# Will this change to a Trainium2 kernel pass its check?

The kernel runs 3 model parts in a row (jina, sd15, granite350) on the 8 cores of one Trainium2 chip. It is written with Tile and Bass and kept as a source tree under src/, which a build step joins into one file. The check builds it, runs it in the instruction-level simulator with the race detector on, and compares the outputs with a reference. The source before the change passes.

## The change

~~~diff
--- a/src/granite/run.py
+++ b/src/granite/run.py
@@ -1,9 +1,11 @@
 from src.common import exchange
 from src.common.exchange import HALF, ONE, send
 from src.common.steps import hands, steps
-from src.granite import attend as gattend, ffn as gffn, qkv as gqkv
-def attention(k):
+from src.granite import attend as gattend, ffn as gffn, loads as gloads, qkv as gqkv
+def attention(k, parted):
     port, w = k.port, hands(k)
+    k.stream.hold(port["gx"].here())
+    gloads.output(k, parted)
     steps(gqkv.project(k, port["gx"].here()), w(7))
     steps(gqkv.rotate(k), w(6), w(2))
     gqkv.new_values(k)
--- a/src/jina/run.py
+++ b/src/jina/run.py
@@ -17,9 +17,7 @@
     loads.later(k)
     loads.last(k)
     s.w_in = {}
-    sloads.take(k, ("g_a", "b_a", "wk", "wq", "wv", "wo", "g_c", "b_c"))
-    sloads.biases(k)
-    sloads.take(k, ("wcq", "wco", "g_m", "b_m"))
+    sloads.take(k, ("g_a", "b_a", "wk", "wq", "wv"))
     consts.warm(k, 9)
 def project(k):
     j = k.j
@@ -61,7 +59,10 @@
     sloads.take(k, ("mem", "wck", "wcv"), (j.q_in, j.k_in, j.v_in))
     k.stream.hold(port["jm2"].here())
     gone = attended + tuple(port[f"jm{t}"].gone() for t in range(3))
-    gloads.cache(k, "k", range(6), gone)
+    sloads.take(k, ("wo", "g_c", "b_c"))
+    sloads.biases(k)
+    sloads.take(k, ("wcq", "wco", "g_m", "b_m"))
+    gloads.cache(k, "k", range(2), gone)
     proj.turned(k, 0, row[0])
     row[2] = proj.project(k, 2, k.acc.take(k.pe))
     proj.moments(k, row[1])
@@ -85,7 +86,7 @@
     send(k, port["sx"], HALF, first.moves_rows(k))
     k.stream.hold(port["js0"].here())
     sloads.take(k, ("wgate", "wup", "wdown"))
-    gloads.cache(k, "k", (6, 7), gone)
+    gloads.cache(k, "k", range(2, 5), gone)
     k.nc.scalar.preload_act_table_set(EXP)
     raised = last(k)
     ffn.down(k, 1)
--- a/src/schedule.py
+++ b/src/schedule.py
@@ -27,8 +27,8 @@
         with section(k, "layers"):
             jrun.start(k)
             free = jrun.jina(k, jrun.project(k))
-            crossed = srun.sd15(k, *free)
-            grun.attention(k)
+            crossed, parted = srun.sd15(k, *free)
+            grun.attention(k, parted)
         for i in range(2):
             deliver(k, f"y{i}", (k.port["grm"], k.port[f"y{i}"]), getattr(k, f"y{i}"), outs[i])
         with section(k, "granite"):
--- a/src/sd15/run.py
+++ b/src/sd15/run.py
@@ -7,9 +7,9 @@
 def sd15(k, attended, projected, raised):
     j, s, port, w = k.j, k.s, k.port, hands(k)
     k.stream.hold(port["sh"].here())
+    gloads.turns(k, attended)
+    gloads.cache(k, "k", range(5, 8), attended)
     gloads.cache(k, "v", range(4), projected)
-    gloads.projections(k, attended)
-    gloads.turns(k, attended)
     turned = first.turned(k, port["sh"].here())
     send(k, port["y0"], ONE, finish.moves_rows(k, (0,), j.jy0), (port["sx"].here(),), senders=8)
     sloads.spread(k, "g_c", "b_c")
@@ -23,9 +23,8 @@
     sattend.memory(k)
     keys.turn(k, attended, 0)
     k.stream.hold(port["srm"].here())
+    gloads.projections(k, attended)
     gloads.cache(k, "v", range(4, 8), projected)
-    for n in ("gate", "up"):
-        gloads.ffn(k, n, raised)
     sloads.spread(k, "g_m", "b_m")
     steps(output.output(k, port["srm"], s.srm, s.swo, "sd15_b_o", s.sx, (s.sg_c, [s.gc_in]), (s.sb_c, [s.bc_in]), (port["sx"].here(), s.w_in["wo"], s.w_in["b_o"])),
           w(5), w(5), lambda: keys.turn(k, attended, 1, 2))
@@ -38,8 +37,9 @@
     keys.rotation(k)
     keys.gain(k)
     k.stream.hold(port["src"].here())
+    for n in ("gate", "up"):
+        gloads.ffn(k, n, raised)
     gloads.ffn(k, "down", parted)
-    gloads.output(k, parted)
     steps(output.output(k, port["src"], s.src, s.swco, "sd15_b_co", s.sx2, (s.sg_m, [s.gm_in]), (s.sb_m, [s.bm_in]), (s.x2_in, s.w_in["wco"], s.w_in["b_co"])),
           w(5), w(5), lambda: (k.nc.scalar.preload_act_table_set(GELU), w(3)()))
     crossed = last(k)
@@ -51,5 +51,5 @@
     send(k, port["gx"], HALF, sffn.moves_odd(k), odd)
     send(k, port["y1"], ONE, sffn.moves_rows(k), rows, senders=8)
     keys.turn(k, attended, 4, 5, 6, 7)
-    return crossed
+    return crossed, parted
 
~~~

## Review

The diff moves the calls gloads.cache, gloads.projections, gloads.ffn and gloads.output between holds of the stream. Which files define or call these loaders, and where are the stream and its hold defined?

~~~text
$ grep -rnE 'gloads\.|def (cache|turns|projections|ffn|output|take|biases|hold|later|last|spread)\b|stream\b.*=|import.*loads' src
src/schedule.py:25:        k.stream = Stream(k)
src/common/stream.py:15:    def hold(self, *ticks):
src/common/order.py:35:    def take(self, *lanes):
src/common/consts.py:42:                ticks.append(k.stream.load(k.flat[row : row + r, : (b - a) // r], src[a:b].rearrange("(r c) -> r c", r=r), (k.flat_clear,), lane))
src/common/steps.py:7:def last(k):
src/jina/run.py:4:from src.granite import config as gconfig, loads as gloads
src/jina/run.py:5:from src.jina import attend, config, ffn, finish, loads, proj, qkv
src/jina/run.py:6:from src.sd15 import config as sconfig, first, loads as sloads
src/jina/run.py:64:    gloads.cache(k, "k", range(6), gone)
src/jina/run.py:88:    gloads.cache(k, "k", (6, 7), gone)
src/jina/loads.py:14:    def take(name):
src/jina/loads.py:35:def later(k):
src/jina/loads.py:43:def last(k):
src/sd15/output.py:5:def output(k, port, mix, weight, name, res, gain, shift, ready):
src/sd15/run.py:4:from src.granite import keys, loads as gloads
src/sd15/run.py:6:from src.sd15 import attend as sattend, ffn as sffn, first, loads as sloads, output
src/sd15/run.py:10:    gloads.cache(k, "v", range(4), projected)
src/sd15/run.py:11:    gloads.projections(k, attended)
src/sd15/run.py:12:    gloads.turns(k, attended)
src/sd15/run.py:26:    gloads.cache(k, "v", range(4, 8), projected)
src/sd15/run.py:28:        gloads.ffn(k, n, raised)
src/sd15/run.py:41:    gloads.ffn(k, "down", parted)
src/sd15/run.py:42:    gloads.output(k, parted)
src/sd15/loads.py:3:def take(k, names, after=()):
src/sd15/loads.py:8:            s.w_in[n] = k.stream.load(out, rows(ins[full]), after=after)
src/sd15/loads.py:10:            s.w_in[n] = k.stream.load(out, ins[full][:, :], after=after)
src/sd15/loads.py:13:def biases(k):
src/sd15/loads.py:16:def spread(k, *names):
src/granite/ffn.py:7:def output(k, arrived, after):
src/granite/loads.py:3:def cache(k, n, pieces, after):
src/granite/loads.py:8:def turns(k, after):
src/granite/loads.py:9:    k.g.in_["cs"] = [k.stream.load(k.g.gcs[:, i, :], k.ins[f"granite350_{n}"][0, :].partition_broadcast(64), after=after) for i, n in enumerate(("cos", "sin"))]
src/granite/loads.py:10:def projections(k, after):
src/granite/loads.py:13:def output(k, after):
src/granite/loads.py:17:def ffn(k, name, after):
src/granite/loads.py:18:    k.g.in_[name] = k.stream.load(getattr(k.g, f"gw{name}"), rows(k.ins[f"granite350_w_{name}"]), after=after)
~~~

The grep showed cache, turns, projections, output and ffn defined at src/granite/loads.py lines 3 to 18, and hold at src/common/stream.py line 15. Which tiles does each loader write, and what does the after argument guard?

~~~text
$ cat -n src/granite/loads.py | sed -n '1,30p'
1	from src.common.base import rows
2	from src.granite.config import E
3	def cache(k, n, pieces, after):
4	    g, st = k.g, k.stream
5	    src = k.ins[f"granite350_{n}_past"][:, 0].rearrange("(t i w) (p s) e -> t s w p i e", t=2, w=2, s=2)
6	    for t, s, w in ((i // 4, i // 2 % 2, i % 2) for i in pieces):
7	        g.in_.setdefault(n, []).append(st.load(getattr(g, f"g{n}c")[:, 16 * t : 16 * t + 16, s, E * w : E * w + E], src[t, s, w], after=after))
8	def turns(k, after):
9	    k.g.in_["cs"] = [k.stream.load(k.g.gcs[:, i, :], k.ins[f"granite350_{n}"][0, :].partition_broadcast(64), after=after) for i, n in enumerate(("cos", "sin"))]
10	def projections(k, after):
11	    g, st = k.g, k.stream
12	    g.in_["qkv"] = [st.load(g.gwqkv[:, :, a:b], rows(k.ins[f"granite350_w_{n}"]), after=after) for n, a, b in (("q", 0, 256), ("k", 256, 320), ("v", 320, 384))]
13	def output(k, after):
14	    g, st = k.g, k.stream
15	    g.in_["o"] = st.load(g.gwo, rows(k.ins["granite350_w_o"]), after=after)
16	    g.in_["g_m"] = st.load(g.gg_m, k.ins["granite350_g_m"][:].partition_broadcast(64), after=after)
17	def ffn(k, name, after):
18	    k.g.in_[name] = k.stream.load(getattr(k.g, f"gw{name}"), rows(k.ins[f"granite350_w_{name}"]), after=after)
~~~

The grep placed hold at src/common/stream.py line 15. How does the stream order its loads, on which queue and lanes, and what does hold add to the loads after it?

~~~text
$ cat -n src/common/stream.py | sed -n '1,50p'
1	DEPTH = 24
2	class Stream:
3	    def __init__(self, k):
4	        self.k, self.n = k, 0
5	        self.sems = [k.tc.alloc_semaphore(f"load_{i}") for i in range(DEPTH)]
6	        self.count = [0] * DEPTH
7	    def _turn(self, lane, after):
8	        i = self.n % DEPTH
9	        self.n += 1
10	        lane.wait(*after)
11	        if self.count[i]:
12	            lane.wait((self.sems[i], self.count[i]))
13	        self.count[i] += 16
14	        return self.sems[i], self.count[i]
15	    def hold(self, *ticks):
16	        self.k.sp.wait(*ticks)
17	    def load(self, out, in_, after=(), lane=None):
18	        lane = lane or self.k.sp
19	        sem, n = self._turn(lane, after)
20	        lane.eng.dma_start(out=out, in_=in_).then_inc(sem, 16)
21	        return sem, n
22	    def load_by_rank(self, out, source, after=()):
23	        sem, n = self._turn(self.k.sp, after)
24	        for arm in self.k.nc.sync.switch_core_id(n=128):
25	            self.k.nc.sync.dma_start(out=out, in_=source(arm.logical % 8)).then_inc(sem, 16)
26	        return sem, n
~~~

The stream waits the after ticks on one lane (k.sp by default), reuses 24 semaphores in turn, and hold makes k.sp wait. The loaders write gkc, gvc, gcs, gwqkv, gwo, gg_m and the ffn weights. From the diff of src/jina/run.py: which ticks make gone and attended, and who waits on the moved sd15 loads?

~~~text
$ cat -n src/jina/run.py | sed -n '1,80p'
1	from src.common import consts, norm
2	from src.common.exchange import HALF, send
3	from src.common.steps import EXP, GELU, hands, last, steps
4	from src.granite import config as gconfig, loads as gloads
5	from src.jina import attend, config, ffn, finish, loads, proj, qkv
6	from src.sd15 import config as sconfig, first, loads as sloads
7	def start(k):
8	    j, s = k.j, k.s
9	    k.nc.scalar.preload_act_table_set(EXP)
10	    consts.build(k)
11	    consts.clear_rows(k, j.jposk)
12	    loads.early(k)
13	    consts.clear_rows(k, j.jg_a, j.jb_a, j.jg_m, j.jb_m, s.sg_a, s.sb_a, s.sg_c, s.sb_c, s.sg_m, s.sb_m)
14	    consts.build_rest(k)
15	    loads.small(k)
16	    k.vectors = consts.vectors(k, config.VECTORS + sconfig.VECTORS + gconfig.VECTORS, 64)
17	    loads.later(k)
18	    loads.last(k)
19	    s.w_in = {}
20	    sloads.take(k, ("g_a", "b_a", "wk", "wq", "wv", "wo", "g_c", "b_c"))
21	    sloads.biases(k)
22	    sloads.take(k, ("wcq", "wco", "g_m", "b_m"))
23	    consts.warm(k, 9)
24	def project(k):
25	    j = k.j
26	    qkv.tile(k, 0)
27	    consts.warm(k, 16)
28	    qkv.tile(k, 1)
29	    qkv.tile(k, 2)
30	    consts.warm(k, 8)
31	    qkv.values(k, 0)
32	    qkv.values(k, 1)
33	    qkv.values(k, 2)
34	    consts.turn_vectors(k, k.first_vectors)
35	    qkv.prepare(k)
36	    qkv.keys(k, 0)
37	    qkv.tile(k, 3)
38	    qkv.tile(k, 4)
39	    qkv.values(k, 3)
40	    attend.positions(k)
41	    gaps = [attend.gaps(k, 0)]
42	    j.made = [attend.bias(k, gaps[0], hd) for hd in range(3)]
43	    qkv.tile(k, 5)
44	    qkv.values(k, 4)
45	    qkv.keys(k, 1)
46	    qkv.queries(k, 0, config.OWN)
47	    gaps += [attend.gaps(k, t) for t in (1, 2)]
48	    return gaps
49	def jina(k, gaps):
50	    j, s, port, w = k.j, k.s, k.port, hands(k)
51	    row = {}
52	    def rest():
53	        consts.turn_vectors(k, k.vectors)
54	        j.ga_in, j.ba_in = (consts.spread_row(k, getattr(j, f"j{n}"), j.w_in[n]) for n in ("g_a", "b_a"))
55	    attend.pipeline(k, gaps, j.made, [lambda: (qkv.values(k, 5), w(6)()), *[w(5)] * 7, lambda: (w(5)(), rest()),
56	                                      w(4), lambda: row.update({0: proj.project(k, 0, k.acc.take(k.pe))}), w(2)])
57	    attended = last(k)
58	    proj.moments(k, row[0])
59	    proj.norm_here(k, 0, row[0])
60	    row[1] = proj.project(k, 1, k.acc.take(k.pe))
61	    sloads.take(k, ("mem", "wck", "wcv"), (j.q_in, j.k_in, j.v_in))
62	    k.stream.hold(port["jm2"].here())
63	    gone = attended + tuple(port[f"jm{t}"].gone() for t in range(3))
64	    gloads.cache(k, "k", range(6), gone)
65	    proj.turned(k, 0, row[0])
66	    row[2] = proj.project(k, 2, k.acc.take(k.pe))
67	    proj.moments(k, row[1])
68	    proj.root_apart(k, row[1], norm.inverse_root)
69	    proj.norm_apart(k, 1, row[1])
70	    k.nc.scalar.preload_act_table_set(GELU)
71	    proj.moments(k, row[2])
72	    steps(ffn.up(k, (0,)))
73	    ffn.down(k, 0)
74	    proj.root_apart(k, row[2], norm.inverse_root_by_dve)
75	    proj.norm_apart(k, 2, row[2])
76	    projected = (k.pe.sem, k.pe.n), (k.pool.sem, k.pool.n)
77	    proj.turned(k, 1, row[1])
78	    w(6)()
79	    j.gm_in, j.bm_in = (consts.spread_row(k, getattr(j, f"j{n}"), j.w_in[n]) for n in ("g_m", "b_m"))
80	    sloads.spread(k, "g_a", "b_a")
~~~

The lines gave gone as attended plus the three jm gone ticks, and the k loads on sp after a hold of jm2. From the diff hunk at line 85: what does jina return as attended, projected and raised, and which steps precede the loads under js0?

~~~text
$ cat -n src/jina/run.py | sed -n '80,130p'
80	    sloads.spread(k, "g_a", "b_a")
81	    others = ffn.up(k, (1, 2))
82	    more = lambda n: lambda: [next(others, None) for _ in range(n)]
83	    steps(finish.tiles(k, (0,), j.jy0, norm.inverse_root_by_dve), lambda: (proj.turned(k, 2, row[2], (k.act, k.act)), more(1)()), more(1), more(1))
84	    steps(first.normed(k, j.y_in), more(1), more(3))
85	    send(k, port["sx"], HALF, first.moves_rows(k))
86	    k.stream.hold(port["js0"].here())
87	    sloads.take(k, ("wgate", "wup", "wdown"))
88	    gloads.cache(k, "k", (6, 7), gone)
89	    k.nc.scalar.preload_act_table_set(EXP)
90	    raised = last(k)
91	    ffn.down(k, 1)
92	    return gone, (*j.x1T_in[2], *projected), raised
~~~

Jina returns gone as the first value, so attended in sd15 carries the jm gone ticks. From the diff, wo, g_c, b_c, the biases, wcq, wco, g_m and b_m move behind the jm2 hold. Which tiles do take and biases write, and what does spread require of them?

~~~text
$ cat -n src/sd15/loads.py | sed -n '1,30p'
1	from src.common.base import rows
2	from src.common.consts import load_bias, load_row, spread_row
3	def take(k, names, after=()):
4	    s, ins = k.s, k.ins
5	    for n in names:
6	        out, full = getattr(s, f"s{n}"), f"sd15_{n if n[0] != 'w' else 'w_' + n[1:]}"
7	        if n[0] == "w":
8	            s.w_in[n] = k.stream.load(out, rows(ins[full]), after=after)
9	        elif n == "mem":
10	            s.w_in[n] = k.stream.load(out, ins[full][:, :], after=after)
11	        else:
12	            s.w_in[n] = load_row(k, out, full, after)
13	def biases(k):
14	    for n in ("b_o", "b_co", "b_down"):
15	        k.s.w_in[n] = load_bias(k, f"sd15_{n}")
16	def spread(k, *names):
17	    s = k.s
18	    for n in names:
19	        setattr(s, n.replace("_", "") + "_in", spread_row(k, getattr(s, f"s{n}"), s.w_in[n]))
~~~

Take writes each s-prefixed tile with the given after ticks, and the moved rows and biases go through load_row and load_bias of consts; what those two write is not shown yet. From the four hunks of src/sd15/run.py: what are parted, the order of holds around the moved loads, and which steps read the keys first?

~~~text
$ cat -n src/sd15/run.py | sed -n '1,56p'
1	from src.common import norm
2	from src.common.exchange import HALF, ONE, send
3	from src.common.steps import EXP, GELU, hands, last, steps
4	from src.granite import keys, loads as gloads
5	from src.jina import ffn as jffn, finish
6	from src.sd15 import attend as sattend, ffn as sffn, first, loads as sloads, output
7	def sd15(k, attended, projected, raised):
8	    j, s, port, w = k.j, k.s, k.port, hands(k)
9	    k.stream.hold(port["sh"].here())
10	    gloads.cache(k, "v", range(4), projected)
11	    gloads.projections(k, attended)
12	    gloads.turns(k, attended)
13	    turned = first.turned(k, port["sh"].here())
14	    send(k, port["y0"], ONE, finish.moves_rows(k, (0,), j.jy0), (port["sx"].here(),), senders=8)
15	    sloads.spread(k, "g_c", "b_c")
16	    w(4)()
17	    kT = sattend.keys(k, (*turned, s.w_in["wk"]))
18	    qT = sattend.queries(k, s.swq, (*turned, s.w_in["wq"]))
19	    v = sattend.values(k, (*turned, s.w_in["wv"]))
20	    w(2)()
21	    steps(sattend.attend(k, port["srm"], s.skT, lambda r: s.sv[:, r, :], 256, (kT, qT, v), s.smix, s.srm), None, lambda: jffn.down(k, 2))
22	    parted = last(k) + tuple(port[f"js{t}"].gone() for t in range(3))
23	    sattend.memory(k)
24	    keys.turn(k, attended, 0)
25	    k.stream.hold(port["srm"].here())
26	    gloads.cache(k, "v", range(4, 8), projected)
27	    for n in ("gate", "up"):
28	        gloads.ffn(k, n, raised)
29	    sloads.spread(k, "g_m", "b_m")
30	    steps(output.output(k, port["srm"], s.srm, s.swo, "sd15_b_o", s.sx, (s.sg_c, [s.gc_in]), (s.sb_c, [s.bc_in]), (port["sx"].here(), s.w_in["wo"], s.w_in["b_o"])),
31	          w(5), w(5), lambda: keys.turn(k, attended, 1, 2))
32	    qT = sattend.queries(k, s.swcq, (*s.hT_in, s.w_in["wcq"]))
33	    w(3)()
34	    steps(sattend.attend(k, port["src"], s.skTm, lambda r: s.svm, 128, (qT, s.mem_in), s.smixc, s.src), w(8))
35	    steps(finish.tiles(k, (1, 2), j.jy12, norm.inverse_root))
36	    send(k, port["y0"], ONE, finish.moves_rows(k, (1, 2), j.jy12), (j.y_in,), senders=8)
37	    keys.turn(k, attended, 3)
38	    keys.rotation(k)
39	    keys.gain(k)
40	    k.stream.hold(port["src"].here())
41	    gloads.ffn(k, "down", parted)
42	    gloads.output(k, parted)
43	    steps(output.output(k, port["src"], s.src, s.swco, "sd15_b_co", s.sx2, (s.sg_m, [s.gm_in]), (s.sb_m, [s.bm_in]), (s.x2_in, s.w_in["wco"], s.w_in["b_co"])),
44	          w(5), w(5), lambda: (k.nc.scalar.preload_act_table_set(GELU), w(3)()))
45	    crossed = last(k)
46	    keys.clear_queries(k, crossed)
47	    steps(sffn.up(k))
48	    k.nc.scalar.preload_act_table_set(EXP)
49	    sffn.down(k)
50	    odd, rows = sffn.total(k, port["srs"].here())
51	    send(k, port["gx"], HALF, sffn.moves_odd(k), odd)
52	    send(k, port["y1"], ONE, sffn.moves_rows(k), rows, senders=8)
53	    keys.turn(k, attended, 4, 5, 6, 7)
54	    return crossed
~~~

The run lines show parted is the last engine ticks after sd15 self attention plus the js gone ticks, and gate and up now load behind the src hold and gwo and gg_m behind gx. Where are gkc, gvc, gcs, gwqkv, gwo, gg_m, gwgate, gwup and gwdown placed and read, beside wo, wco and wcq?

~~~text
$ grep -rnE 'gkc|gvc|gcs|gwqkv|gwo|gg_m|gwgate|gwup|gwdown|"swo|"swco|"wcq|in_\["|\bplan\b|arena' src
src/schedule.py:3:from src.common.arena import Arena
src/schedule.py:7:from src.granite import plan as gplan, run as grun
src/schedule.py:8:from src.jina import plan as jplan, run as jrun
src/schedule.py:9:from src.sd15 import plan as splan, run as srun
src/schedule.py:14:        k.arena = Arena(k, stack)
src/schedule.py:15:        for space, plan in ((k, consts.PLAN), (k.j, jplan.PLAN), (k.s, splan.PLAN), (k.g, gplan.PLAN)):
src/schedule.py:16:            k.arena.fill(space, plan)
src/schedule.py:17:        k.arena.banks(k)
src/schedule.py:23:            k.arena.rows(k, i, out.shape)
src/common/section.py:12:    k.arena.named()
src/common/section.py:17:        done[fin, len(k.lanes)] = k.arena.named()
src/common/arena.py:21:        stack.enter_context(k.nc.sbuf_tensor("arena", [128, SIZE // 4], F32))
src/common/arena.py:36:    def fill(self, space, plan):
src/common/arena.py:37:        for zone, name, shape, dtype in plan:
src/jina/run.py:22:    sloads.take(k, ("wcq", "wco", "g_m", "b_m"))
src/sd15/plan.py:8:    ("sd", "swq", [128, KT, W], BF), ("sd", "swk", [128, KT, W], BF), ("sd", "swv", [128, KT, W], BF), ("sd", "swo", [128, KT, D], BF),
src/sd15/plan.py:9:    ("sd", "swcq", [128, KT, W], BF), ("sd", "swco", [128, KT, D], BF),
src/sd15/run.py:32:    qT = sattend.queries(k, s.swcq, (*s.hT_in, s.w_in["wcq"]))
src/build.py:3:The modules import each other as usual, by full path: "from src.common.arena import place", "from src.common import arena".
src/granite/plan.py:6:    ("gcache", "gkc", [128, PAIRS, 2, 2 * E], BF), ("gval", "gvc", [128, PAIRS, 2, 2 * E], BF),
src/granite/plan.py:7:    ("gcache", "gcs", [N, 2, 32], BF), ("gcache", "grot", [N, 2, 2, 32], F32), ("gcache", "gwqkv", [128, KT, 384], BF),
src/granite/plan.py:14:    ("gffn", "gwgate", [128, KT, 128 * FM], BF), ("gffn", "gwup", [128, KT, 128 * FM], BF), ("gffn", "ghn", [N, D], BF),
src/granite/plan.py:15:    ("gffn", "gwdown", [128, FM, D], BF), ("gffn", None, 4096, None), ("gffn", "gwo", [128, KT, D], BF), ("gffn", "gg_m", [N, D], BF),
src/granite/ffn.py:11:    k.pe.wait(arrived, g.in_["o"])
src/granite/ffn.py:12:    done = [k.pe.mark(product(k, acc.ap[:N, b, :], [(g.grm[:, c, :], g.gwo[:, c, lo:hi]) for c in range(KT)])) for b, (lo, hi) in enumerate(HALVES)]
src/granite/ffn.py:24:    k.dve.wait(root, g.in_["g_m"])
src/granite/ffn.py:25:    ticks = [k.dve.mark(nc.vector.scalar_tensor_tensor(out=g.ghn[:, lo:hi], in0=g.gx2[:, lo:hi], scalar=st.ap[:N, 15:16], in1=g.gg_m[:, lo:hi],
src/granite/ffn.py:36:    k.pe.wait(g.in_["gate"], g.in_["up"], *g.h2_in)
src/granite/ffn.py:37:    for c, w in ((0, g.gwgate), (1, g.gwup)):
src/granite/ffn.py:53:    k.pe.wait(g.in_["down"], *hidden)
src/granite/ffn.py:54:    done = [k.pe.mark(product(k, acc.ap[:N, b, :], [(g.ghid[:, m, :], g.gwdown[:, m, lo:hi]) for m in range(FM)])) for b, (lo, hi) in enumerate(HALVES)]
src/granite/loads.py:9:    k.g.in_["cs"] = [k.stream.load(k.g.gcs[:, i, :], k.ins[f"granite350_{n}"][0, :].partition_broadcast(64), after=after) for i, n in enumerate(("cos", "sin"))]
src/granite/loads.py:12:    g.in_["qkv"] = [st.load(g.gwqkv[:, :, a:b], rows(k.ins[f"granite350_w_{n}"]), after=after) for n, a, b in (("q", 0, 256), ("k", 256, 320), ("v", 320, 384))]
src/granite/loads.py:15:    g.in_["o"] = st.load(g.gwo, rows(k.ins["granite350_w_o"]), after=after)
src/granite/loads.py:16:    g.in_["g_m"] = st.load(g.gg_m, k.ins["granite350_g_m"][:].partition_broadcast(64), after=after)
src/granite/attend.py:36:        k.pe.wait(*g.in_["v"][4 * t : 4 * t + 4], *g.weights_in[t])
src/granite/attend.py:41:                nc.tensor.matmul(out, lhsT=g.gvc[:, 16 * t + i, s, :], rhs=g.gpT[:, t, s, c : c + 8], start=s == 0, stop=False)
src/granite/qkv.py:30:    g.qkv, g.qkv_slot = k.pe.mark(product(k, mm.ap[:N, :384], [(g.gxT[:, c % 5, :], g.gwqkv[:, c, :]) for c in range(KT)])), mm
src/granite/keys.py:7:    k.pe.wait(*g.in_["k"][4 * (i // 4) : 4 * (i // 4) + 4], k.ident_in)
src/granite/keys.py:10:            mm = nc.tensor.transpose(tr.bf[:, 256 * a + 128 * s : 256 * a + 128 * s + 128], g.gkc[:, 4 * i + a, s, :], k.ident)
(46 lines in all)
~~~

The grep shows zones: sd for swo, swcq and swco, gcache for gkc, gcs and gwqkv, gval for gvc, gffn for gwgate to gg_m; keys.py line 7 waits on four k pieces per half. From the Arena named by schedule.py: where does each zone begin and end, and which zones overlap?

~~~text
$ cat -n src/common/arena.py | sed -n '1,60p'
1	from contextlib import ExitStack
2	from concourse import mybir
3	from src.common.base import BF, F32, Space
4	from src.common.order import Ring
5	ZONES = {
6	    "keep": (0, 28928),
7	    "att": (28928, 43200),
8	    "pro": (72128, 16896),
9	    "ffn": (89024, 54336),
10	    "short": (143360, 20736),
11	    "sd": (164096, 47104),
12	    "gcache": (28928, 43200), "gval": (72128, 16896), "gffn": (89024, 54336),
13	    "sact": (143360, 13824), "sfirst": (157184, 6912), "slate": (157184, 6912),
14	    "gturn": (164096, 16512), "gact": (180608, 11200),
15	}
16	SIZE = 212736
17	class Arena:
18	    def __init__(self, k, stack: ExitStack):
19	        self.nc, self.tensors, self.dram = k.nc, [], []
20	        self.base = -(-k.nc.sbuf_base // 32) * 32
21	        stack.enter_context(k.nc.sbuf_tensor("arena", [128, SIZE // 4], F32))
22	        self.used = {z: 0 for z in ZONES}
23	        self.psum = stack.enter_context(k.nc.psum_tensor("banks", [128, 8, 512], F32))
24	        k.tensors["psum"] = self.psum
25	    def place(self, space, zone, name, shape, dtype):
26	        first, size = ZONES[zone]
27	        at = self.used[zone]
28	        n = mybir.dt.size(dtype)
29	        for d in shape[1:]:
30	            n *= d
31	        self.used[zone] = at + -(-n // 32) * 32
32	        assert self.used[zone] <= size, f"zone {zone} is full at {name}: {self.used[zone]}"
33	        t = self.nc.alloc_sbuf_tensor_at(name, list(shape), dtype, offset=self.base + first + at)
34	        self.tensors.append(t)
35	        space.tensors[name] = t
36	    def fill(self, space, plan):
37	        for zone, name, shape, dtype in plan:
38	            if name is None:
39	                self.used[zone] += shape
40	            else:
41	                self.place(space, zone, name, shape, dtype)
42	    def named(self):
43	        names, Space.named = Space.named, set()
44	        return [t[:] for t in [*self.tensors, self.psum, *self.dram] if t.name in names]
45	    def rows(self, k, i, shape):
46	        t = self.nc.dram_tensor(f"rows_{i}", list(shape), BF)
47	        self.dram.append(t)
48	        k.tensors[f"y{i}"] = t
49	    def banks(self, k):
50	        one = Ring(k, "psum", lambda p: [p[:, i, :] for i in range(4)])
51	        k.tr, k.mm = one.part(0, 1), one.part(2, 3)
52	        k.acc = Ring(k, "psum", lambda p: [p[:, 4:6, :], p[:, 6:8, :]])
~~~

Arena lines place gcache on att (28928), gval on pro and gffn on ffn, while gturn and gact begin inside sd at 164096 and 180608. Hazard: turns now precede the projected wait, as k pieces 5 to 7 still do. From the gplan grep hits, at which offsets do gkc, gcs, grot, gwqkv and the gffn tiles lie?

~~~text
$ cat -n src/granite/plan.py | sed -n '1,24p'
1	from src.common.base import BF, F32
2	from src.common.order import Ring, split
3	from src.granite.config import D, E, FM, KT, N, PAIRS, S, X
4	PLAN = (
5	    ("keep", "gx", [N, X], BF), ("keep", "grm", [128, KT, N], BF), ("keep", "grs", [N, D], BF),
6	    ("gcache", "gkc", [128, PAIRS, 2, 2 * E], BF), ("gval", "gvc", [128, PAIRS, 2, 2 * E], BF),
7	    ("gcache", "gcs", [N, 2, 32], BF), ("gcache", "grot", [N, 2, 2, 32], F32), ("gcache", "gwqkv", [128, KT, 384], BF),
8	    ("gcache", "gkT", [128, PAIRS, S + 2], BF), ("gcache", "gt1", [N, 5, 2, 32], F32), ("gcache", "gt2", [N, 5, 2, 32], F32),
9	    ("gact", "gqb", [128, 2, 16, 128], BF), ("gact", "gxT", [128, 5, N], BF), ("gact", "gvn", [N, E], BF), ("gact", "gvx", [128, 2, 128], BF),
10	    ("gact", "gst", [128, 2, 8], F32), ("gact", "gp", [128, 2, S + 2], BF),
11	    ("gturn", "gxn", [N, X], BF), ("gturn", "gqd", [N, 5, 2, E], BF), ("gturn", "gpT", [128, 2, 2, 128], BF), ("gturn", "gdn", [128, 2, 128], BF),
12	    ("gturn", "gmix", [128, 2, N], BF), ("gturn", "gact", [128, 2, 128], F32), ("gturn", "ghid", [128, FM, N], BF),
13	    ("gturn", "gx2", [N, D], F32), ("gturn", "gpart", [N, D], BF), ("gturn", "gy", [16, D], BF), ("gturn", "gh2T", [128, KT, N], BF),
14	    ("gffn", "gwgate", [128, KT, 128 * FM], BF), ("gffn", "gwup", [128, KT, 128 * FM], BF), ("gffn", "ghn", [N, D], BF),
15	    ("gffn", "gwdown", [128, FM, D], BF), ("gffn", None, 4096, None), ("gffn", "gwo", [128, KT, D], BF), ("gffn", "gg_m", [N, D], BF),
16	)
17	def rings(k):
18	    g = k.g
19	    g.in_ = {}
20	    g.st, g.p, g.act = (Ring(g, n, split(2)) for n in ("gst", "gp", "gact"))
21	    g.weights_in = [None] * 2
~~~

In gcache the order is gkc, gcs, grot, gwqkv, gkT, so gcs starts right behind gkc; the gffn zone holds gwgate, gwup, ghn, gwdown, a gap of 4096, gwo and gg_m. From jplan in schedule.py: which Jina tiles lie in att under gkc and gcs, and which in ffn and sd?

~~~text
$ cat -n src/jina/plan.py | sed -n '1,30p'
1	from src.common.base import BF, F32
2	from src.common.order import Ring, split
3	from src.jina.config import D, FM, KT, OWN, T
4	PLAN = (
5	    ("keep", "jrm", [128, 3, 6, 128], BF), ("keep", "jrs", [128, 3, D], BF),
6	    ("short", "jx_other", [128, 3, D], BF), ("short", "jxT", [128, KT, T], BF),
7	    ("short", "jwq", [128, KT, 192], BF), ("short", "jwk", [128, KT, 192], BF), ("short", "jwv", [128, KT, 192], BF),
8	    ("att", "jkT", [128, 2, T], BF), ("att", "jqT", [128, 2, OWN], BF), ("att", "jv", [128, 6, 192], BF),
9	    ("att", "jposk", [128, T], F32), ("att", "jposq", [128, 3], F32), ("att", "jslope", [128, 4], BF), ("att", "jslopef", [128, 4], F32),
10	    ("att", "jgap", [128, 3, T], F32), ("att", "jbias", [128, 3, T], F32), ("att", "js", [128, 2, T], F32),
11	    ("att", "jp", [128, 2, T], BF), ("att", "jpT", [128, 2, 6, 128], BF), ("att", "jst", [128, 4, 4], F32),
12	    ("att", "jmix", [128, 2, 192], BF), ("att", "jmab", [128, 3, 128], BF), ("att", "jmc", [64, 3, 128], BF),
13	    ("pro", "jx", [128, 3, D], BF), ("pro", "jwo", [128, 6, D], BF), ("pro", "jg_a", [128, D], BF), ("pro", "jb_a", [128, D], BF),
14	    ("ffn", "jwgate", [128, KT, 128 * FM], BF), ("ffn", "jwup", [128, KT, 128 * FM], BF), ("ffn", "jwdown", [128, FM, D], BF),
15	    ("ffn", "jg_m", [64, D], BF), ("ffn", "jb_m", [64, D], BF),
16	    ("ffn", "jx1", [128, 3, D], BF), ("ffn", "jx1T", [128, KT, OWN], BF),
17	    ("ffn", "jhid", [128, FM, OWN], BF), ("ffn", "jg", [128, 2, 256], F32),
18	    ("ffn", "jpart", [128, 3, D], BF), ("ffn", "jy0", [32, D], BF), ("ffn", "jy12", [64, D], BF),
19	)
20	def rings(k):
21	    j = k.j
22	    j.bias, j.s, j.p, j.pT = (Ring(j, n, split(c)) for n, c in (("jbias", 3), ("js", 2), ("jp", 2), ("jpT", 2)))
23	    j.st, j.gact = Ring(j, "jst", split(4)), Ring(j, "jg", split(2))
24	    j.mix, j.gap = Ring(j, "jmix", split(2)), Ring(j, "jgap", split(3))
25	    j.xT_in, j.x1T_in, j.hid_in = [None] * 6, [None] * 3, [None] * 3
~~~

With T taken as 768 and D as 768 (likely, fits att's 43200), jgap spans att bytes 10080 to 19296, so gcs at 16384 to 16512 overlays jgap slot 2; sd holds no Jina tile here. Open: rows and biases. From the consts import in src/sd15/loads.py: on which lane and into which tiles do load_row, load_bias and clear_rows write?

~~~text
$ cat -n src/common/consts.py | sed -n '1,80p'
1	from concourse.masks import make_identity
2	from src.common.base import ALU, BF, F32
3	from src.common.order import Ring, split
4	PLAN = (
5	    ("keep", "zero", [128, 256], BF), ("keep", "ident", [128, 128], BF), ("keep", "quarter", [128, 128], BF),
6	    ("keep", "ones", [128, 128], BF), ("keep", "ones4", [128, 128], BF),
7	    ("keep", "stack4", [128, 32], BF), ("keep", "odd4", [128, 16], BF), ("keep", "stack16", [64, 16], BF),
8	    ("keep", "spread", [64, 2, 128], BF), ("keep", "flat", [128, 128], BF), ("keep", "cols", [128, 128], F32),
9	    ("keep", "brow0", [128, 768], BF), ("keep", "brow1", [128, 640], BF),
10	    ("keep", "ln", [128, 4, 16], F32),
11	)
12	BIAS = {"jina_b_o": (0, 0), "jina_b_down": (0, 32), "sd15_b_o": (0, 64), "sd15_b_co": (1, 0), "sd15_b_down": (1, 32)}
13	def build(k):
14	    nc, k.col = k.nc, {}
15	    k.zero_in = k.pool.mark(nc.gpsimd.memset(k.zero, 0.0))
16	    nc.gpsimd.memset(k.ident, 0.0)
17	    k.pool.then(nc.gpsimd.memset(k.flat, 0.0))
18	    k.flat_clear = k.pool.mark(nc.gpsimd.memset(k.ones, 1.0))
19	    make_identity(nc, k.ident, nomemset=True)
20	    k.ident_in = k.pool.mark(nc.gpsimd.memset(k.ones4, 0.25))
21	def build_rest(k):
22	    nc = k.nc
23	    k.pool.wait(k.ident_in)
24	    nc.gpsimd.tensor_scalar(out=k.quarter, in0=k.ident, scalar1=0.25, scalar2=None, op0=ALU.mult)
25	    for t in range(2):
26	        nc.gpsimd.tensor_copy(out=k.spread[:, t, :].rearrange("p (c g) -> p c g", g=4),
27	                              in_=k.ident[:64, 32 * t : 32 * t + 32].unsqueeze(2).to_broadcast([64, 32, 4]))
28	    for out, n, size in ((k.stack4, 32, 128), (k.stack16, 16, 64)):
29	        k.pool.then(nc.gpsimd.tensor_copy(out=out, in_=k.ident[:size, 0:n]))
30	        for i in range(1, size // n):
31	            k.pool.then(nc.gpsimd.tensor_tensor(out=out, in0=out, in1=k.ident[:size, n * i : n * i + n], op=ALU.add))
32	    odd = k.stack4.rearrange("p (i w) -> p w i", w=2)[:, 1]
33	    k.consts_in = k.pool.mark(nc.gpsimd.tensor_copy(out=k.odd4, in_=odd))
34	def vectors(k, names, row, lane=None):
35	    ticks, first = [], row
36	    for name, n, width in names:
37	        src = k.ins[name][:]
38	        full, rest = divmod(n, width)
39	        k.col[name] = row
40	        for a, b, r in ((0, full * width, full), (full * width, n, 1 if rest else 0)):
41	            if r:
42	                ticks.append(k.stream.load(k.flat[row : row + r, : (b - a) // r], src[a:b].rearrange("(r c) -> r c", r=r), (k.flat_clear,), lane))
43	                row += r
44	    return first, row, ticks
45	def turn_vectors(k, loaded):
46	    nc = k.nc
47	    first, end, ticks = loaded
48	    n = 32 if first == 0 else 64
49	    assert end <= first + n
50	    slot = k.tr.take(k.pe)
51	    k.pe.wait(*ticks, k.ident_in)
52	    k.dve.wait(k.pe.mark(nc.tensor.transpose(slot.bf[:, :n], k.flat[first : first + n, :], k.ident[first : first + n, first : first + n])))
53	    k.cols_in = k.dve.mark(nc.vector.tensor_copy(out=k.cols[:, first : first + n], in_=slot.bf[:, :n]))
54	    slot.free = (k.cols_in,)
55	def column(k, name, i=0, n=128):
56	    c = k.col[name] + i
57	    return k.cols[:n, c : c + 1]
58	def bias_row(k, name):
59	    i, at = BIAS[name]
60	    n = k.ins[name].shape[0]
61	    return getattr(k, f"brow{i}")[at : at + 1, :n], at
62	def load_bias(k, name):
63	    return k.stream.load(bias_row(k, name)[0], k.ins[name][:].unsqueeze(0))
64	def quadrants(out):
65	    return out[0 : out.shape[0] : 32, :]
66	def load_row(k, out, name, after=()):
67	    q = quadrants(out)
68	    return k.stream.load(q, k.ins[name][:].partition_broadcast(q.shape[0]), (k.rows_clear, *after))
69	def clear_rows(k, *outs):
70	    for out in outs:
71	        inst = k.nc.gpsimd.memset(out.bitcast(F32), 0.0)
72	    k.rows_clear = k.pool.mark(inst)
73	def spread_row(k, out, loaded):
74	    k.dve.wait(loaded)
75	    words = out.bitcast(F32)
76	    return k.dve.mark(k.nc.vector.stream_shuffle(out=words, in_=words, mask=[0] * 32))
77	def bias_pair(k, name, lo, hi, quarter=False):
78	    row, at = bias_row(k, name)
79	    return (k.ones4 if quarter else k.ones)[at : at + 1, :], row[:, lo:hi]
80	def warm(k, n):
~~~

The last lines show load_row waiting on rows_clear, load_bias writing separate partitions of brow0 and brow1, and a default lane of k.sp for both. Open: src/sd15/plan.py, last in src/common/steps.py, the send lane and the Granite waits on qkv and cs were not read. Which result does the check give for loads that move later and turns that lose the projected wait?

## Verdict

1. The change delays sd15 wo, the rows g_c, b_c, g_m and b_m, the biases, wcq and wco, k pieces 2 to 7, projections, gate, up and output. Turns now precede the projected wait of the v loads, as k pieces 5 to 7 still do.
2. Lost wait: gcs follows gkc at att bytes 16384 to 16512 (granite/plan.py:6-7), likely with PAIRS 32 and E 64. That is jgap slot 2, 16224 to 19296 (jina/plan.py:8-12, likely T 768). gkc already covers 16224 to 16384 of this slot, and the old pieces 6 and 7 were issued under gone before projected. Jina returns gone as attended (jina/run.py:92), so turns keep that guard. jst and jmix lie near the end of att, beyond gcs.
3. Moved sd15 loads: the zone sd holds no tile of jina/plan.py. load_row keeps rows_clear, and load_bias writes its own row. Output, queries and spread_row receive the w_in ticks.
4. Ring: a load that reuses a semaphore waits for the previous count of that semaphore (stream.py:7-14), and every load returns its own tick.
5. Deadlock: the gx hold stands after the four sends in sd15 of src/sd15/run.py. keys.py:7 needs k pieces 0 to 3 (holds jm2, js0) and then 4 to 7 (hold js0 for 4, sh for 5 to 7), all issued earlier. granite/ffn.py waits for o, g_m, gate, up and down.
6. Heaviest risk: the race on gcs, likely closed by gone. Unread and open: sd15/plan.py, last, the send lane, and the waits on qkv and cs.

Forecast: passes.

## The check

~~~text
tile_stack_jina_sd15_granite350.py: 38 modules, 1604 lines
Relative error of output 0 in the simulator: 4.839e-03
Relative error of output 1 in the simulator: 7.716e-03
Relative error of output 2 in the simulator: 8.059e-03
1 passed
~~~

## What the pass rests on

The check passed. The earlier grep printed src/granite/keys.py line 7, where k.pe waits on four k pieces before transposes of gkc. Which engines and other waits stand in turn, and does anything besides line 7 tie the transposes to the gkc loads?

~~~text
$ cat -n src/granite/keys.py | sed -n '1,45p'
1	from src.common.base import ALU, F32
2	from src.common.blocks import copy
3	from src.granite.config import KT, S
4	def turned(k, i, lane, after):
5	    g, nc = k.g, k.nc
6	    tr = k.tr.take(k.pe)
7	    k.pe.wait(*g.in_["k"][4 * (i // 4) : 4 * (i // 4) + 4], k.ident_in)
8	    for a in range(4):
9	        for s in range(2):
10	            mm = nc.tensor.transpose(tr.bf[:, 256 * a + 128 * s : 256 * a + 128 * s + 128], g.gkc[:, 4 * i + a, s, :], k.ident)
11	    lane.wait(k.pe.mark(mm), *after)
12	    g.keys_in = copy(k, lane, g.gkT[:, 4 * i : 4 * i + 4, 0:S], tr.bf.rearrange("p (a s) -> p a s", a=4))
13	    tr.free = (g.keys_in,)
14	def clear_queries(k, after):
15	    k.pool.wait(*after)
16	    k.g.clear_in = k.pool.mark(k.nc.gpsimd.memset(k.g.gqb.bitcast(F32), 0.0))
17	def gain(k):
18	    g = k.g
19	    k.dve.wait(k.cols_in, *g.in_["qkv"])
20	    for c in range(KT):
21	        at = k.col["granite350_g_a"] + c
22	        inst = k.nc.vector.tensor_scalar(out=g.gwqkv[:, c, :], in0=g.gwqkv[:, c, :], scalar1=k.cols[:, at : at + 1], scalar2=None, op0=ALU.mult)
23	    g.gain_in = k.dve.mark(inst)
24	def rotation(k):
25	    g, nc = k.g, k.nc
26	    k.dve.wait(*g.in_["cs"])
27	    for i in range(2):
28	        nc.vector.tensor_copy(out=g.grot[:, 0, i, :], in_=g.gcs[:, 0, :])
29	    nc.vector.tensor_scalar(out=g.grot[:, 1, 0, :], in0=g.gcs[:, 1, :], scalar1=-1.0, scalar2=None, op0=ALU.mult)
30	    g.rot_in = k.dve.mark(nc.vector.tensor_copy(out=g.grot[:, 1, 1, :], in_=g.gcs[:, 1, :]))
31	def turn(k, after, *which):
32	    for i in which:
33	        turned(k, i, k.dve if i % 2 else k.act, after)
~~~

Turn hands turned k.act or k.dve as the lane of the copy, while the transposes run on PE; within keys.py line 7 alone names the k ticks before the transposes read gkc; rotation and gain wait on cs and qkv. The k loads now sit behind the jm2, js0 and sh holds. Does the race detector report gkc once line 7 keeps just ident_in?

The change spreads the eight gkc loads over the jm2, js0 and sh holds; the transposes of src/granite/keys.py depend, as before, on line 7, which makes k.pe wait for the four load ticks of its half. Each piece adds 16 to its load semaphore (stream.py:20), and sp's order says nothing to k.pe about its completion. With the k ticks taken out and ident_in kept, the transposes of gkc should have no ordering with those DMA writes, although the bytes have likely arrived by then in simulated time.

~~~diff
--- a/src/granite/keys.py
+++ b/src/granite/keys.py
@@ -4,7 +4,7 @@
 def turned(k, i, lane, after):
     g, nc = k.g, k.nc
     tr = k.tr.take(k.pe)
-    k.pe.wait(*g.in_["k"][4 * (i // 4) : 4 * (i // 4) + 4], k.ident_in)
+    k.pe.wait(k.ident_in)
     for a in range(4):
         for s in range(2):
             mm = nc.tensor.transpose(tr.bf[:, 256 * a + 128 * s : 256 * a + 128 * s + 128], g.gkc[:, 4 * i + a, s, :], k.ident)
~~~

Data race: the race detector raises RaceCondition between a DMA write of gkc and a PE transpose that reads it, likely at the first keys.turn; the build itself should pass.

~~~text
tile_stack_jina_sd15_granite350.py: 38 modules, 1604 lines
E   concourse.bass_interp.WorkerRaceCondition: Worker process crashed during simulation: 1 (exit code 1), 2 (exit code 1), 3 (exit code 1), 4 (exit code 1), 5 (exit code 1), 6 (exit code 1), 7 (exit code 1), 8 (exit code 1)
E   Worker 1 raised bass_rust.RaceCondition: Single-core race (core 0)
E   READ(timed_kernel/gkc_193) without proper synchronization with prior op WRITE(timed_kernel/gkc_193) that updates load_3 to 48, but this READ only waited on load_3 >= 32. The prior op is SDMA packets on HWDGE queue of SP (qSPDynamicHW) engines 0,1,2,3,4,5,6,7,8,9,10,11,12,13,14,15 (#45 on engine 0).
E   Prior Instruction I-3372 :  SP DMACopy wait:S[load_3]>=32 out=[dt.bfloat16@timed_kernel/gkc_193_set:[[8192, 128], [256, 16], [1, 64]]] in=[dt.bfloat16@granite350_k_past_set:[[128, 128], [32768, 16], [1, 64]]] queue=qSPDynamicHW mode=Copy oob_is_err=True cce_op=AluOpType.bypass single_packet=False ant_dge_precooked=True  update:S[load_3]+=16 layer=timed_kernel
E   Current Instruction I-5831 :  PE Matmult out=[dt.bfloat16@banks_set:[[8192, 128], [1, 128]]] in=[dt.bfloat16@timed_kernel/ident_95_set:[[128, 128], [1, 128]], dt.bfloat16@timed_kernel/gkc_193_set:[[8192, 128], [1, 128]]] start_tensor_calc=True stop_tensor_calc=True is_transpose=True tile_size=(128, 128) tile_position=(0, 0)  layer=timed_kernel
E   Prior WRITE AP: PhysicalAccessPattern(ap=[[8192, 128], [256, 16], [1, 64]], offset=0, dtype=dt.bfloat16, dynamic_ap_info=None, memref='timed_kernel/gkc_193', memsetref='timed_kernel/gkc_193_set', shape_register=None, bass_ap=None)
E   Current READ AP: PhysicalAccessPattern(ap=[[8192, 128], [1, 128]], offset=0, dtype=dt.bfloat16, dynamic_ap_info=None, memref='timed_kernel/gkc_193', memsetref='timed_kernel/gkc_193_set', shape_register=None, bass_ap=None)
E   Shadow view of prior WRITE:580
E   Shadow view of current READ:862
E   Prior Instruction Traceback:
E     File "test_sim_stack_jina_sd15_granite350.py", line 1161, in test_tile_stack_jina_sd15_granite350
E       _rtest()
E     File "test_sim_stack_jina_sd15_granite350.py", line 867, in test_tile_stack_jina_sd15_granite350
E       _ret = tile_stack_jina_sd15_granite350_kernel(tc, ins, outs)
E     File "src/main.py:8, in tile_stack_jina_sd15_granite350_kernel
E       schedule__run(tc, ins, outs)
E     File "src/schedule.py:29, in schedule__run
E       free = jina_run__jina(k, jina_run__project(k))
E     File "src/jina/run.py:65, in jina_run__jina
E       granite_loads__cache(k, "k", range(2), gone)
E     File "src/granite/loads.py:7, in granite_loads__cache
E       g.in_.setdefault(n, []).append(st.load(getattr(g, f"g{n}c")[:, 16 * t : 16 * t + 16, s, granite_config__E * w : granite_config__E * w + granite_config__E], src[t, s, w], after=after))
E     File "src/common/stream.py:20, in load
E       lane.eng.dma_start(out=out, in_=in_).then_inc(sem, 16)
E   Current Instruction Traceback:
E     File "test_sim_stack_jina_sd15_granite350.py", line 1161, in test_tile_stack_jina_sd15_granite350
E       _rtest()
E     File "test_sim_stack_jina_sd15_granite350.py", line 867, in test_tile_stack_jina_sd15_granite350
E       _ret = tile_stack_jina_sd15_granite350_kernel(tc, ins, outs)
E     File "src/main.py:8, in tile_stack_jina_sd15_granite350_kernel
E       schedule__run(tc, ins, outs)
E     File "src/schedule.py:30, in schedule__run
E       crossed, parted = sd15_run__sd15(k, *free)
E     File "src/sd15/run.py:24, in sd15_run__sd15
E       granite_keys__turn(k, attended, 0)
E     File "src/granite/keys.py:33, in granite_keys__turn
E       granite_keys__turned(k, i, k.dve if i % 2 else k.act, after)
E     File "src/granite/keys.py:10, in granite_keys__turned
E       mm = nc.tensor.transpose(tr.bf[:, 256 * a + 128 * s : 256 * a + 128 * s + 128], g.gkc[:, 4 * i + a, s, :], k.ident)
E   caused by RuntimeError: in instruction I-5831: OpDebugInfo(OpDebugInfoData { op_name: None, tensorizer_id: None, filename: Some("tile_stack_jina_sd15_granite350.py"), lineno: Some(1278), bass_funcname: Some("granite_keys__turned"), kernel_name: Some("test_tile_stack_jina_sd15_granite350:timed_kernel"), 
E   (The other workers' errors are in this exception's `raised`, and on stderr.)
1 failed
~~~

## Why

Six of the eight gkc loads move to later holds on SP: pieces 2 to 4 to js0, 5 to 7 to sh; pieces 0 and 1 stay under jm2. Line 7 of src/granite/keys.py still makes k.pe wait for the four load ticks of its half before the transposes. With those ticks removed from the changed kernel, the race detector raised RaceCondition: a gkc load from the range(2) call updates load_3 to 48, while the PE read had waited only for load_3 >= 32. This bears out the read wait alone, on an unmoved piece; no run isolates the gone guard of the writes, the earlier gcs loads or the other moved loads. In these runs the gkc transposes held with the piece ticks awaited on PE, in both load orders, and in the changed order failed without them.

Read before the verdict: src/granite/loads.py:1-30, src/common/stream.py:1-50, src/jina/run.py:1-80, src/jina/run.py:80-130, src/sd15/loads.py:1-30, src/sd15/run.py:1-56, src/common/arena.py:1-60, src/granite/plan.py:1-24, src/jina/plan.py:1-30, src/common/consts.py:1-80.
